# Will this change to a Trainium2 kernel pass its check?

The kernel runs 3 model parts in a row (pythia410, gru, glmedge) on the 8 cores of one Trainium2 chip. It is written with Tile and Bass and kept as a source tree under src/, which a build step joins into one file. The check builds it, runs it in the instruction-level simulator with the race detector on, and compares the outputs with a reference. The source before the change passes.

## The change

~~~diff
--- a/src/gru/cell.py
+++ b/src/gru/cell.py
@@ -2,38 +2,37 @@
 from src.common.types import ACT, ALU, BF16, F32, P
 from src.common.weave import Do
 from src.gru import config as c
-def drive(kit, st, u, blocks):
-    nc, x_t, held = kit.nc, None, None
-    for step in range(c.PAIR):
-        i = c.PAIR * u + step
-        take = ("bank", "g_x_t") if step == 0 else ("bank",)
-        piece = yield Do({"PE": costs.pe(c.ROWS, 8)}, until=(("p_gather", i), "g_first"), take=take)
-        if step == 0:
-            held = piece.slots[1]
-            x_t = kit.new("g_x_t", [P, c.TILES, P], BF16, held)
-        ps = kit.bank(piece.slots[0], [P, c.TILES, c.ROWS], F32)
+def drive(kit, st, i):
+    nc, key = kit.nc, ("p_gather", i)
+    u, s = divmod(i, c.PAIR)
+    piece = yield Do({"PE": costs.pe(c.ROWS, 8)}, until=(key, "g_first"), take=("bank",))
+    ps = kit.bank(piece.slots[0], [P, c.TILES, c.ROWS], F32)
+    rows = kit.exchange.slots[key][0]
+    for j in range(c.TILES):
+        one = nc.tensor.matmul(ps[:, j, :], lhsT=rows[:, j * P : (j + 1) * P], rhs=st.odd[:], start=True, stop=True)
+        kit.exchange.read(key, one)
+    last = yield Do(costs.evac(512), take=("g_x_t",))
+    x_t = kit.new("g_x_t", [P, c.TILES, c.ROWS], BF16, last.slots[0])
+    kit.copy(last.engine, x_t[:], ps[:])
+    kit.give(piece.slots[0])
+    kit.post(("gx", i))
+    piece = yield Do({"PE": costs.pe(c.ROWS, 27)}, until=(("g_in", 2), "g_bias"), take=() if s else ("hold",))
+    if s == 0:
+        st.units[u] = kit.bank(7, [P, 4, c.PAIR, c.ROWS], F32), piece.slots[0]
+    acc = st.units[u][0]
+    for gate in range(3):
+        out = acc[:, gate, s, :]
         for j in range(c.TILES):
-            one = nc.tensor.matmul(ps[:, j, :], lhsT=blocks(i)[:, j * P : (j + 1) * P], rhs=st.odd[:], start=True, stop=True)
-            kit.exchange.read(("p_gather", i), one)
-        last = yield Do(costs.evac(512))
-        kit.copy(last.engine, x_t[:, :, step * c.ROWS : (step + 1) * c.ROWS], ps[:])
-        kit.give(piece.slots[0])
-        kit.post(("gx", i))
-    piece = yield Do({"PE": costs.pe(P, 27)}, until=(("g_in", 2), "g_bias"), take=("hold",))
-    acc = kit.bank(7, [P, 4, c.PAIR, c.ROWS], F32)
-    for gate in range(3):
-        cut = slice(gate * P, (gate + 1) * P)
-        for j in range(c.TILES):
-            first = gate + j == 0
-            nc.tensor.matmul(acc[:, gate, :, :], lhsT=st.w_in[:, gate, j, :], rhs=x_t[:, j, :], start=first, stop=False, skip_group_check=True)
-        nc.tensor.matmul(acc[:, gate, :, :], lhsT=st.bias[:, cut], rhs=kit.consts.first[:], start=False, stop=False, skip_group_check=True)
-    kit.give(held)
-    st.units[u] = acc, piece.slots[0]
-    kit.post(("drive", u))
+            first = s + gate + j == 0
+            nc.tensor.matmul(out, lhsT=st.w_in[:, gate, j, :], rhs=x_t[:, j, :], start=first, stop=False, skip_group_check=True)
+        bias = st.bias[:, gate * P : (gate + 1) * P]
+        nc.tensor.matmul(out, lhsT=bias, rhs=kit.consts.first[:, 0 : c.ROWS], start=False, stop=False, skip_group_check=True)
+    kit.give(*last.slots)
+    kit.post(("drive", i))
 def step(kit, st, i):
     nc = kit.nc
     u, s = divmod(i, c.PAIR)
-    yield Do({"PE": costs.pe(c.ROWS, 24)}, until=(("drive", u), ("g_state", i - 1), ("g_back", 2)))
+    yield Do({"PE": costs.pe(c.ROWS, 24)}, until=(("drive", i), ("g_state", i - 1), ("g_back", 2)))
     acc, hold = st.units[u]
     state = kit.exchange.slots["g_state", i - 1][0] if i else st.first
     for gate in range(3):
--- a/src/gru/plan.py
+++ b/src/gru/plan.py
@@ -14,7 +14,7 @@
     "g_h0_own": (256, 1),
     "g_h0_t": (1024, 1),
     "g_half": (256, 2),
-    "g_x_t": (2048, 1),
+    "g_x_t": (1024, 2),
     "g_gates": (512, 2),
     "g_small": (256, 12),
     "g_new": (128, 2),
--- a/src/schedule.py
+++ b/src/schedule.py
@@ -37,12 +37,11 @@
 def gru(kit):
     st = g_loads.start(kit, 1.0)
     st.states = kit.states
-    blocks = lambda i: kit.exchange.slots["p_gather", i][0]
     for i in range(g.STEPS):
+        kit.spawn(cell.drive(kit, st, i), t.STEP)
         kit.spawn(cell.step(kit, st, i), t.STEP)
     for u in range(g.UNITS):
         rank = t.UNITS[u]
-        kit.spawn(cell.drive(kit, st, u, blocks), t.STEP)
         kit.spawn(tail.residual(kit, st, u), rank)
         kit.spawn(tail.mixed(kit, st, u), rank)
         kit.spawn(tail.mlp(kit, st, u, rank), rank)
@@ -81,7 +80,7 @@
         end = kit.weave.run()
         if REPORT:
             at = kit.weave.posted
-            for name, n in (("x", 10), ("hat_t", 10), ("parts", 10), ("p_out", 10), ("drive", 4), ("g_state", 8), ("g_total", 4), ("e_kt", 6)):
+            for name, n in (("x", 10), ("hat_t", 10), ("parts", 10), ("p_out", 10), ("drive", 8), ("g_state", 8), ("g_total", 4), ("e_kt", 6)):
                 print(f"{name:8}", " ".join(f"{at[name, i]:6.1f}" for i in range(n)))
             print({k: round(at[k]) for k in ("w_qk", "w_v", "qkv", "w_up", "up", "pid", "w_down", ("g_in", 2), ("g_back", 2), "g_up", ("g_down", 1), "e_small", "e_placed", "e_parts", "e_split", "e_final")})
         for entry in kit.weave.log:
~~~

## Review

The diff rewrites drive in src/gru/cell.py from one run per unit to one per step, with the hold slot taken only at the even step. This look reads the whole file to answer: how does step use st.units, the hold slot and the accumulating bank after drive has posted, and who gives the hold slot back?

~~~text
$ cat -n src/gru/cell.py | sed -n '1,80p'
1	from src.common import costs
2	from src.common.types import ACT, ALU, BF16, F32, P
3	from src.common.weave import Do
4	from src.gru import config as c
5	def drive(kit, st, u, blocks):
6	    nc, x_t, held = kit.nc, None, None
7	    for step in range(c.PAIR):
8	        i = c.PAIR * u + step
9	        take = ("bank", "g_x_t") if step == 0 else ("bank",)
10	        piece = yield Do({"PE": costs.pe(c.ROWS, 8)}, until=(("p_gather", i), "g_first"), take=take)
11	        if step == 0:
12	            held = piece.slots[1]
13	            x_t = kit.new("g_x_t", [P, c.TILES, P], BF16, held)
14	        ps = kit.bank(piece.slots[0], [P, c.TILES, c.ROWS], F32)
15	        for j in range(c.TILES):
16	            one = nc.tensor.matmul(ps[:, j, :], lhsT=blocks(i)[:, j * P : (j + 1) * P], rhs=st.odd[:], start=True, stop=True)
17	            kit.exchange.read(("p_gather", i), one)
18	        last = yield Do(costs.evac(512))
19	        kit.copy(last.engine, x_t[:, :, step * c.ROWS : (step + 1) * c.ROWS], ps[:])
20	        kit.give(piece.slots[0])
21	        kit.post(("gx", i))
22	    piece = yield Do({"PE": costs.pe(P, 27)}, until=(("g_in", 2), "g_bias"), take=("hold",))
23	    acc = kit.bank(7, [P, 4, c.PAIR, c.ROWS], F32)
24	    for gate in range(3):
25	        cut = slice(gate * P, (gate + 1) * P)
26	        for j in range(c.TILES):
27	            first = gate + j == 0
28	            nc.tensor.matmul(acc[:, gate, :, :], lhsT=st.w_in[:, gate, j, :], rhs=x_t[:, j, :], start=first, stop=False, skip_group_check=True)
29	        nc.tensor.matmul(acc[:, gate, :, :], lhsT=st.bias[:, cut], rhs=kit.consts.first[:], start=False, stop=False, skip_group_check=True)
30	    kit.give(held)
31	    st.units[u] = acc, piece.slots[0]
32	    kit.post(("drive", u))
33	def step(kit, st, i):
34	    nc = kit.nc
35	    u, s = divmod(i, c.PAIR)
36	    yield Do({"PE": costs.pe(c.ROWS, 24)}, until=(("drive", u), ("g_state", i - 1), ("g_back", 2)))
37	    acc, hold = st.units[u]
38	    state = kit.exchange.slots["g_state", i - 1][0] if i else st.first
39	    for gate in range(3):
40	        for j in range(c.TILES):
41	            last = j == c.TILES - 1
42	            one = nc.tensor.matmul(acc[:, 1 + gate, s, :], lhsT=st.w_back[:, gate, j, :], rhs=state[:, j, :], start=False, stop=last, skip_group_check=True)
43	            if i:
44	                kit.exchange.read(("g_state", i - 1), one)
45	    kit.post(("step", i))
46	    yield Do({"ACT": costs.act(P)})
47	    rz = kit.new("g_gates", [P, 2, c.ROWS], F32)
48	    nc.scalar.activation(rz[:], acc[:, 1:3, s, :], ACT.Tanh, scale=0.5)
49	    reset, inner, fresh, kept, minus, kept_half = (kit.new("g_small", [P, c.ROWS], F32)[:] for _ in range(6))
50	    piece = yield Do({"DVE": 2 * costs.dve(64)})
51	    nc.vector.scalar_tensor_tensor(reset, rz[:, 0, :], 1.0, acc[:, 3, s, :], ALU.add, ALU.mult)
52	    nc.vector.scalar_tensor_tensor(inner, reset, 0.5, acc[:, 0, s, :], ALU.mult, ALU.add)
53	    if s == c.PAIR - 1:
54	        kit.give(hold)
55	    end = piece.end
56	    yield Do({"DVE": costs.dve(32)}, after=end)
57	    nc.vector.scalar_tensor_tensor(kept, rz[:, 1, :], 1.0, st.half[:], ALU.add, ALU.mult)
58	    yield Do({"ACT": costs.act(64)}, after=end)
59	    nc.scalar.activation(fresh, inner, ACT.Tanh)
60	    piece = yield Do({"DVE": 2 * costs.dve(32)}, take=("g_new",))
61	    nc.vector.scalar_tensor_tensor(minus, rz[:, 1, :], 1.0, fresh, ALU.subtract, ALU.mult)
62	    new = kit.new("g_new", [P, c.ROWS], BF16, piece.slots[0])
63	    nc.vector.scalar_tensor_tensor(new[:], minus, -0.5, kept, ALU.mult, ALU.add)
64	    kit.spawn(keep(kit, st, kept, kept_half, minus, piece.end), 0)
65	    if u >= 2 and s == 0:
66	        yield from kit.exchange.observe(("g_mixed", u - 2))
67	    yield from kit.exchange.slices(("g_state", i), new[:], after=piece.end)
68	    kit.give(*piece.slots)
69	def keep(kit, st, kept, kept_half, minus, end):
70	    nc = kit.nc
71	    yield Do({"DVE": 2 * costs.dve(32)}, after=end)
72	    nc.vector.tensor_scalar(kept_half, kept, 0.5, None, ALU.mult)
73	    half = kit.new("g_half", [P, c.ROWS], F32)
74	    nc.vector.scalar_tensor_tensor(half[:], minus, -0.25, kept_half, ALU.mult, ALU.add)
75	    st.half = half
~~~

Lines 36 to 54 show step reads acc and hold from st.units[u], and its odd step gives hold back at line 54. In the diff the odd drive takes no hold and indexes st.units[u] directly, so it may outrun the even drive. This look asks where hold, slots and banks are defined and taken in src/.

~~~text
$ grep -rnE '"hold"|def (bank|new|give|post|copy|spawn)\b|g_x_t|st\.units|"drive"|"gx"|STEP\b|PAIR\b' src
src/gru/config.py:6:PAIR = 2
src/gru/config.py:7:UNITS = STEPS // PAIR
src/gru/tail.py:14:    piece = yield Do({"PE": costs.pe(P, 9)}, until=(("g_state", c.PAIR * u + 1), "g_out", "g_small"), take=("bank",))
src/gru/tail.py:19:        for s in range(c.PAIR):
src/gru/tail.py:20:            kit.exchange.read(("g_state", c.PAIR * u + s), one)
src/gru/cell.py:7:    for step in range(c.PAIR):
src/gru/cell.py:8:        i = c.PAIR * u + step
src/gru/cell.py:9:        take = ("bank", "g_x_t") if step == 0 else ("bank",)
src/gru/cell.py:13:            x_t = kit.new("g_x_t", [P, c.TILES, P], BF16, held)
src/gru/cell.py:21:        kit.post(("gx", i))
src/gru/cell.py:22:    piece = yield Do({"PE": costs.pe(P, 27)}, until=(("g_in", 2), "g_bias"), take=("hold",))
src/gru/cell.py:23:    acc = kit.bank(7, [P, 4, c.PAIR, c.ROWS], F32)
src/gru/cell.py:31:    st.units[u] = acc, piece.slots[0]
src/gru/cell.py:32:    kit.post(("drive", u))
src/gru/cell.py:35:    u, s = divmod(i, c.PAIR)
src/gru/cell.py:36:    yield Do({"PE": costs.pe(c.ROWS, 24)}, until=(("drive", u), ("g_state", i - 1), ("g_back", 2)))
src/gru/cell.py:37:    acc, hold = st.units[u]
src/gru/cell.py:53:    if s == c.PAIR - 1:
src/gru/plan.py:17:    "g_x_t": (2048, 1),
src/gru/plan.py:43:RINGS = {name: ROWS[name][1] for name in ("g_x_t", "g_hat_t", "g_hid", "g_send", "g_o_send", "g_new", "g_res", "g_mid", "g_hat", "g_own")}
src/gru/plan.py:44:RINGS["hold"] = 1
src/schedule.py:42:        kit.spawn(cell.step(kit, st, i), t.STEP)
src/schedule.py:45:        kit.spawn(cell.drive(kit, st, u, blocks), t.STEP)
src/schedule.py:84:            for name, n in (("x", 10), ("hat_t", 10), ("parts", 10), ("p_out", 10), ("drive", 4), ("g_state", 8), ("g_total", 4), ("e_kt", 6)):
src/common/kit.py:16:    def new(self, name, shape, dtype, slot=None):
src/common/kit.py:18:    def bank(self, slot, shape, dtype):
src/common/kit.py:26:    def copy(self, engine, out, src):
src/common/arena.py:18:    def new(self, name, shape, dtype, slot=None):
src/common/banks.py:9:    def new(self, slot, shape, dtype, name="bank"):
src/common/weave.py:33:    def spawn(self, stage, rank, after=START):
src/common/weave.py:36:    def post(self, key, delay=0.0):
src/common/weave.py:38:    def give(self, *slots):
src/memory.py:33:    states = [kit.new("g_state", [P, g.TILES, g.PAIR, g.ROWS], BF16, i) for i in range(2)]
src/tuning.py:4:STEP = -5.0
src/glmedge/loads.py:44:        yield Do({"SLOT": 0.0}, until=(("p_out", b), ("gx", b), *seen))
~~~

The grep printed weave.spawn at src/common/weave.py:33, "hold" as a ring of one at src/gru/plan.py:44, and bank.new at src/common/banks.py:9. This look reads weave.py, which the diff's Do and take lead to, to answer: in what order are stages started, and can a later drive pass an earlier one that waits for hold?

~~~text
$ cat -n src/common/weave.py | sed -n '1,80p'
1	from src.common.costs import handoff
2	from src.tuning import SLACK
3	LATE = 1e9
4	class Moment(float):
5	    def __new__(cls, time, engine=None):
6	        self = super().__new__(cls, time)
7	        self.engine = engine
8	        return self
9	START = Moment(0.0)
10	class Do:
11	    def __init__(self, costs, after=None, until=(), take=()):
12	        self.costs, self.after, self.until, self.take = costs, after, until, take
13	class Piece:
14	    def __init__(self, engine, end, slots):
15	        self.engine, self.end, self.slots = engine, end, slots
16	class Slot:
17	    def __init__(self, ring, index):
18	        self.ring, self.index, self.time = ring, index, START
19	class Shared:
20	    def __init__(self, kit, tile, slot, readers):
21	        self.kit, self.tile, self.slot, self.readers = kit, tile, slot, readers
22	    def done(self):
23	        self.readers -= 1
24	        if not self.readers:
25	            self.kit.give(self.slot)
26	class Task:
27	    def __init__(self, stage, rank, after):
28	        self.stage, self.rank, self.last, self.do = stage, rank, after, None
29	class Weave:
30	    def __init__(self, rings):
31	        self.rings = {name: [Slot(name, i) for i in range(n)] for name, n in rings.items()}
32	        self.free, self.posted, self.tasks, self.now, self.log = {}, {}, [], START, []
33	    def spawn(self, stage, rank, after=START):
34	        self.tasks.append(Task(stage, rank, after))
35	        self._advance(self.tasks[-1], None)
36	    def post(self, key, delay=0.0):
37	        self.posted[key] = Moment(self.now + delay) if delay else self.now
38	    def give(self, *slots):
39	        for slot in slots:
40	            slot.time = self.now
41	            self.rings[slot.ring].append(slot)
42	    def _advance(self, task, value):
43	        try:
44	            task.do = task.stage.send(value)
45	        except StopIteration:
46	            self.tasks.remove(task)
47	    def _start(self, task):
48	        do = task.do
49	        if any(key not in self.posted for key in do.until):
50	            return LATE, "", 0.0
51	        needs = [self.posted[key] for key in do.until] + [task.last if do.after is None else do.after]
52	        for ring in set(do.take):
53	            slots, count = sorted(s.time for s in self.rings[ring]), do.take.count(ring)
54	            if len(slots) < count:
55	                return LATE, "", 0.0
56	            needs.append(slots[count - 1])
57	        starts = []
58	        for engine, us in do.costs.items():
59	            start = max([self.free.get(engine, START)] + [m + handoff(getattr(m, "engine", None), engine) for m in needs])
60	            starts.append((start + us, start, engine, us))
61	        _, start, engine, us = min(starts)
62	        return start, engine, us
63	    def busy(self):
64	        total = {}
65	        for engine, start, end, *_ in self.log:
66	            total[engine] = total.get(engine, 0.0) + end - start
67	        return total
68	    def run(self):
69	        while self.tasks:
70	            starts = [(*self._start(task), i) for i, task in enumerate(self.tasks)]
71	            first = min(starts)[0]
72	            if first >= LATE:
73	                waits = [(t.rank, t.do.costs, [k for k in t.do.until if k not in self.posted], t.do.take) for t in self.tasks]
74	                raise RuntimeError(f"nothing can go on: {waits}")
75	            _, start, i, engine, us = min((self.tasks[i].rank, s, i, e, us) for s, e, us, i in starts if s <= first + SLACK)
76	            task, taken = self.tasks[i], []
77	            for ring in task.do.take:
78	                slot = min(self.rings[ring], key=lambda s: (s.time, s.index))
79	                self.rings[ring].remove(slot)
80	                taken.append(slot)
~~~

Lines 49 to 62 and 75 start a task once its keys are posted and its slots are free, by rank and start time; nothing in them orders two drives. Open hazards: the odd drive before st.units[u]; a bank held while waiting for g_x_t; start of bank 7. This look asks of src/gru/plan.py: what sizes and rings follow g_x_t?

~~~text
$ cat -n src/gru/plan.py | sed -n '1,60p'
1	ROWS = {
2	    "g_in": (6144, 1),
3	    "g_back": (6144, 1),
4	    "p_up_raw": (8192, 1, "g_in", 0),
5	    "g_bias": (1024, 1),
6	    "g_out": (2048, 1),
7	    "g_up": (4096, 1),
8	    "g_down": (4096, 1),
9	    "g_gains": (16, 2),
10	    "g_raw": (512, 1),
11	    "g_bias_up": (512, 1),
12	    "g_bias_o": (256, 1),
13	    "g_odd": (128, 1),
14	    "g_h0_own": (256, 1),
15	    "g_h0_t": (1024, 1),
16	    "g_half": (256, 2),
17	    "g_x_t": (2048, 1),
18	    "g_gates": (512, 2),
19	    "g_small": (256, 12),
20	    "g_new": (128, 2),
21	    "g_o_send": (512, 1),
22	    "g_hat_t": (2048, 1),
23	    "g_hid": (512, 1),
24	    "g_bias_down": (256, 1),
25	    "g_res": (256, 2),
26	    "g_mid": (512, 2),
27	    "g_hat": (256, 2),
28	    "g_own": (256, 2),
29	    "g_ln_stats": (24, 2),
30	    "g_ln_mean": (8, 2),
31	    "g_ln_apart": (4, 2),
32	    "g_ln_square": (4, 2),
33	    "g_ln_spread": (4, 2),
34	    "g_ln_scale": (4, 2),
35	    "g_send": (2048, 1),
36	    "g_h0": (2048, 1, "g_send", 0),
37	    "g_state": (2048, 2),
38	    "g_mixed": (512, 4),
39	    "g_rows": (2048, 2),
40	    "g_scatter": (2048, 2),
41	    "g_final": (2048, 4),
42	}
43	RINGS = {name: ROWS[name][1] for name in ("g_x_t", "g_hat_t", "g_hid", "g_send", "g_o_send", "g_new", "g_res", "g_mid", "g_hat", "g_own")}
44	RINGS["hold"] = 1
~~~

The same grep pointed to bank.new at src/common/banks.py:9, which the diff calls with 7 at the even step, earlier than the old code did for each unit. This look asks: how many bank slots exist beside bank 7?

~~~text
$ cat -n src/common/banks.py | sed -n '1,40p'
1	from contextlib import ExitStack
2	BANK = 2048
3	SHARED = 7
4	HOLD = 7
5	class Banks:
6	    def __init__(self, tc):
7	        self.stack = ExitStack()
8	        self.pool = self.stack.enter_context(tc.psum_pool(name="banks", bufs=1))
9	    def new(self, slot, shape, dtype, name="bank"):
10	        index = slot if isinstance(slot, int) else slot.index
11	        return self.pool.tile(list(shape), dtype, name=f"{name}{index}", offset=index * BANK)
12	    def close(self):
13	        self.stack.close()
~~~

Plan line 17 and the diff give 2048 times 1 and 1024 times 2 bytes, so the same total; banks.py lines 3, 4 and 11 set SHARED and HOLD to 7 and place by index times 2048. The grep of gx pointed to src/glmedge/loads.py:44. This look asks: what is loaded after gx, and what waits would a late gx stop?

~~~text
$ cat -n src/glmedge/loads.py | sed -n '20,70p'
20	    out = [(("e_wq", i), piece([P, 2, 512], lambda i=i: rows("w_q", i // 4)[:, 2 * (i % 4) : 2 * (i % 4) + 2, :])) for i in range(8)]
21	    for n in ("k", "v"):
22	        out += [((f"e_w{n}", h), piece([P, 8, P], lambda n=n, h=h: rows(f"w_{n}", h))) for h in range(2)]
23	    out += [(("e_k", g), piece([P, 4, 2, P], lambda g=g: cache("k_past", 4 * g))) for g in range(6)]
24	    out += [(("e_v", g), piece([P, 4, 2, P], lambda g=g: cache("v_past", 4 * g))) for g in range(6)]
25	    cells = [(n, q) for n in range(2) for q in range(c.HEADS)]
26	    cut = lambda n, q: w("w_o")[q * P : (q + 1) * P, n * 1024 : (n + 1) * 1024]
27	    return out + [(("e_wo", n, q), piece([P, 1024], lambda n=n, q=q: cut(n, q))) for n, q in cells]
28	def start(kit, rank):
29	    ins, stream, st = kit.ins, kit.stream, SimpleNamespace()
30	    kit.spawn(stream.flow(pieces(kit), "e_piece", until=(("g_down", 1),)), rank)
31	    st.gain = kit.new("e_gain", [P, 2, 8], BF16)
32	    gain = lambda h: ins["glmedge_g_a"][h * c.HALF_WIDTH : (h + 1) * c.HALF_WIDTH].rearrange("(p j) -> p j", j=8)
33	    st.cos, sin = (kit.new("e_turn", [c.HALF, c.TURN], BF16) for _ in range(2))
34	    angle = lambda n: ins["glmedge_" + n][0, :].partition_broadcast(c.HALF)
35	    small = [lambda h=h: (st.gain, st.gain[:, h, :], gain(h)) for h in range(2)]
36	    stream.add(rank, "e_small", *small, lambda: (st.cos, st.cos[:], angle("cos")), lambda: (sin, sin[:], angle("sin")), until=(("g_down", 1),))
37	    pickers(kit, st, rank)
38	    kit.spawn(matrices(kit, st, sin), rank)
39	    kit.spawn(more_slots(kit), rank)
40	    return st
41	def more_slots(kit):
42	    for b in range(8):
43	        seen = [("p_sent", b + BUFFERS)] if b + BUFFERS < 10 else []
44	        yield Do({"SLOT": 0.0}, until=(("p_out", b), ("gx", b), *seen))
45	        kit.give(Slot("e_piece", FIRST + b))
46	def matrices(kit, st, sin):
47	    nc, ident = kit.nc, kit.consts.identity
48	    yield Do({"POOL": 2.0}, until=("e_small", "e_pick"))
49	    st.cross = kit.new("e_cross", [c.HALF, c.TURN, 2], F32)
50	    nc.gpsimd.tensor_scalar(st.cross[:, :, 0], sin[:], -1.0, None, ALU.mult)
51	    nc.gpsimd.tensor_copy(st.cross[:, :, 1], sin[:])
52	    st.same = kit.new("e_same", [c.PAIRS, c.HALF], BF16)
53	    ones = kit.consts.ones[0 : c.PAIRS, 0 : c.HALF]
54	    nc.gpsimd.affine_select(st.same[:], ones, [[-c.HEADS, c.HALF]], ALU.is_ge, 0.0, base=0, channel_multiplier=1)
55	    nc.gpsimd.affine_select(st.same[:], st.same[:], [[c.HEADS, c.HALF]], ALU.is_ge, 0.0, base=c.HEADS - 1, channel_multiplier=-1)
56	    yield Do({"DVE": 0.5})
57	    st.pick_x = kit.new("e_pick_x", [c.SEQS, c.HALF], BF16)
58	    nc.vector.tensor_scalar(st.pick_x[:], st.pick[:], 0.25, None, ALU.mult)
59	    st.place = kit.new("e_place", [c.HALF, 3 * c.HALF], BF16)
60	    nc.vector.memset(st.place[:], 0.0)
61	    nc.vector.tensor_copy(st.place[:, c.HALF : 2 * c.HALF], ident[0 : c.HALF, 0 : c.HALF])
62	    kit.post("e_matrices")
63	def pickers(kit, st, rank):
64	    ident = kit.consts.identity
65	    st.pick = kit.new("e_pick", [c.SEQS, c.HALF], BF16)
66	    half = lambda: (st.pick, st.pick[:], ident[0 : c.SEQS, bass.ds(kit.pid % 2 * c.HALF, c.HALF)])
67	    kit.stream.add(rank, "e_pick", half, until=("pid", "c_identity"))
~~~

Lines 41 to 45 hand on one e_piece slot for each of 8 blocks once p_out and gx of that block are posted, and for some blocks p_sent too, so a late gx would hold those slots up. The diff's second open hazard is banks held while drives wait for g_x_t. This look asks of src/schedule.py: in which order are stages spawned?

~~~text
$ cat -n src/schedule.py | sed -n '1,80p'
1	from src import memory
2	from src.common.kit import Kit
3	from src.common.types import BF16, F32, P
4	from src.common.weave import Do
5	from src.glmedge import attend as e_attend
6	from src.glmedge import config as e
7	from src.glmedge import loads as e_loads
8	from src.glmedge import output as e_output
9	from src.glmedge import query
10	from src.gru import cell, tail
11	from src.gru import config as g
12	from src.gru import loads as g_loads
13	from src.pythia410 import attend, hidden, loads, output, project
14	from src.pythia410 import config as p
15	from src import tuning as t
16	REPORT = True
17	def pythia410(kit):
18	    st = loads.start(kit, 0)
19	    for b in range(p.BLOCKS):
20	        rank = t.BLOCK * b
21	        kit.spawn(project.normalize(kit, st, b), rank + t.NORMALIZE)
22	        kit.spawn(project.qkv(kit, st, b), rank + t.QKV)
23	        kit.spawn(hidden.hidden(kit, st, b), rank + t.HIDDEN)
24	        kit.spawn(attend.attend(kit, st, b, rank + t.ATTEND), rank + t.ATTEND)
25	        kit.spawn(output.parts(kit, st, b, rank + t.PARTS), rank + t.PARTS)
26	        kit.spawn(output.own_rows(kit, st, b), rank + t.OWN)
27	        kit.spawn(output.finish(kit, st, b), rank + t.FINISH)
28	def warm_up(kit):
29	    piece = yield Do({"PE": 4.0}, until=("c_ones",), take=("bank",))
30	    acc = kit.bank(piece.slots[0], [P, P], F32)
31	    for i in range(60):
32	        kit.nc.tensor.matmul(acc[:], lhsT=kit.consts.ones[:], rhs=kit.consts.ones[:], start=True, stop=True)
33	    yield Do({"ACT": 0.3})
34	    junk = kit.new("p_mix", [P, P], BF16)
35	    kit.nc.scalar.copy(junk[:], acc[:])
36	    kit.give(*piece.slots)
37	def gru(kit):
38	    st = g_loads.start(kit, 1.0)
39	    st.states = kit.states
40	    blocks = lambda i: kit.exchange.slots["p_gather", i][0]
41	    for i in range(g.STEPS):
42	        kit.spawn(cell.step(kit, st, i), t.STEP)
43	    for u in range(g.UNITS):
44	        rank = t.UNITS[u]
45	        kit.spawn(cell.drive(kit, st, u, blocks), t.STEP)
46	        kit.spawn(tail.residual(kit, st, u), rank)
47	        kit.spawn(tail.mixed(kit, st, u), rank)
48	        kit.spawn(tail.mlp(kit, st, u, rank), rank)
49	def glmedge(kit):
50	    st = e_loads.start(kit, t.GLM - 10)
51	    st.kt = {}
52	    kit.spawn(query.blank(kit, st), t.GLM)
53	    for n in range(e.HALF // 4):
54	        kit.spawn(e_attend.flip_keys(kit, st, n), t.GLM)
55	    x = lambda: kit.exchange.slots["g_final", 0][0][0 : e.SEQS, :]
56	    def front():
57	        yield from query.normalize(kit, st, x, (("g_final", 0), "e_matrices", "e_pick"))
58	        yield from query.project(kit, st)
59	        heads = yield from query.turn(kit, st)
60	        yield from query.place(kit, st, heads)
61	        weight = yield from e_attend.weights(kit, st)
62	        mix_t = yield from e_attend.mix(kit, st, weight)
63	        yield from e_output.parts(kit, st, mix_t, x, t.GLM)
64	        yield from e_output.finish(kit, st)
65	    kit.spawn(front(), t.GLM)
66	def run(tc, ins, outs):
67	    kit = Kit(tc, ins, outs, memory.ROWS, memory.RINGS)
68	    kit.sum_rows = [kit.new("c_sum", [P, 32], BF16) for _ in range(2)]
69	    kit.sum_rows_whole = [kit.new("c_whole", [P, 32], BF16) for _ in range(2)]
70	    kit.mean_of_pieces, sixteen = kit.new("c_mean", [P, P], F32), kit.new("c_sixteen", [P, 16], BF16)
71	    with kit.exchange.opened(memory.swapped(kit)), tc.manual_schedule():
72	        kit.spawn(kit.consts.stage(), -20.0)
73	        kit.spawn(kit.consts.row_sum("c_halves", p.OWN, 0.5, [(kit.sum_rows[0], 0), (kit.sum_rows[1], 16)]), 4)
74	        kit.spawn(kit.consts.row_sum("c_wholes", g.OWN, 1.0, [(kit.sum_rows_whole[0], 0), (kit.sum_rows_whole[1], 16), (sixteen, 0)]), 14)
75	        kit.spawn(kit.consts.piece_mean(kit.mean_of_pieces, sixteen), 15)
76	        kit.spawn(kit.find_core(), 0.15)
77	        kit.spawn(warm_up(kit), 0.0)
78	        pythia410(kit)
79	        gru(kit)
80	        glmedge(kit)
~~~

Schedule lines 41 to 45 spawn drives by unit and pass one rank, and gathers come per block. A new hazard: start=True now covers one step of bank 7 while the odd step starts nothing and may write while step reads. This look asks: what do the docs say of start and PSUM banks shared by engines?

~~~text
$ grep -rnE 'start=|pending|has_written|zero region|same bank|PSUM bank|2 ?KB|accumulation group|skip_group_check' docs
(library or docs, not printed)
~~~

docs/trainium-docs/engines/06-advanced-details.md lines 150 to 155 say that on TRN2 start clears the written bits, not the data, of the destination's bank in the 32-partition quadrants that the matmul writes; the even drive writes all partitions of acc, so the odd step overwrites first. docs/trainium-docs/programming-models/02-tile.md line 303 says Tile orders two accesses to one bank within a tensor, unless both are matmuls or PE transposes. Both concern acc. This look reads the loads behind g_in, named in drive's until: what gates g_in and g_back, and how is st.units made?

~~~text
$ cat -n src/gru/loads.py | sed -n '1,70p'
1	from types import SimpleNamespace
2	from src.common import costs, fold
3	from src.common.types import ALU, BF16, F32, P
4	from src.common.weave import Do
5	from src.gru import config as c
6	R, Z, N = 0, 1, 2
7	def gates(kit, name, src, order):
8	    out = kit.new(name, [P, 3, c.TILES, P], BF16)
9	    cut = lambda gate: src[:, kit.own(gate * c.WIDTH, P)].rearrange("(j p) n -> p j n", p=P)
10	    return out, [lambda i=i, gate=gate: (out, out[:, i, :, :], cut(gate)) for i, gate in enumerate(order)]
11	def start(kit, rank):
12	    nc, ins, stream, st = kit.nc, kit.ins, kit.stream, SimpleNamespace(units={}, flipped={}, res={}, mid={})
13	    w = lambda n: ins["gru_" + n][:, :]
14	    v = lambda n: ins["gru_" + n][:]
15	    st.w_in, load = gates(kit, "g_in", w("w_in"), (N, R, Z))
16	    st.w_back, more = gates(kit, "g_back", w("w_back"), (R, Z, N))
17	    st.bias = kit.new("g_bias", [P, 4 * P], BF16)
18	    piece = lambda i, gate: (st.bias, st.bias[0:1, i * P : (i + 1) * P], v("b_in")[kit.own(gate * c.WIDTH, P)].unsqueeze(0))
19	    stream.add(rank + 0.1, "g_bias", *(lambda i=i, gate=gate: piece(i, gate) for i, gate in enumerate((N, R, Z))), until=("pid", "g_zero"))
20	    weights = [(("g_in", i), one) for i, one in enumerate(load)] + [(("g_back", i), one) for i, one in enumerate(more)]
21	    kit.spawn(stream.flow(weights, until=("pid", "up", ("up", "bias"))), rank)
22	    h0, own = kit.new("g_h0", [c.ROWS, c.WIDTH], BF16), kit.new("g_h0_own", [c.ROWS, P], BF16)
23	    stream.add(rank + 0.1, "g_h0", lambda: (h0, h0[:], w("h0")), lambda: (own, own[:], w("h0")[:, kit.own(0, P)]), until=("pid",))
24	    first_state(kit, st, h0, own, rank)
25	    st.w_o = kit.new("g_out", [P, c.TILES, P], BF16)
26	    load = [lambda: (st.w_o, st.w_o[:], w("w_o").rearrange("(j p) n -> p j n", p=P))]
27	    more = [lambda: (st.bias_o, st.bias_o[0:1, :], v("b_o").unsqueeze(0))]
28	    (gain, one), (shift, two) = (stream.column("g_gains", v(n), c.TILES) for n in ("g_m", "b_m"))
29	    raw, three = stream.row("g_raw", [v("b_mup")], c.HIDDEN_TILES * P)
30	    st.bias_down = kit.new("g_bias_down", [P, P], BF16)
31	    pieces = v("b_mdown").rearrange("(c f) -> c f", f=P)[:, None, :].to_broadcast([8, c.OWN, P])
32	    last = lambda: (st.bias_down, st.bias_down[:], pieces)
33	    stream.add(rank + 12, "g_small", *more, *one, *two, *three, last, until=("g_zero",))
34	    st.up = kit.new("g_up", [P, c.TILES, c.HIDDEN_TILES * P], BF16)
35	    up, ups = (lambda t: lambda j: t[:, j, :])(st.up), w("w_mup").rearrange("(p j) n -> p j n", j=c.TILES)
36	    st.down, downs = stream.deep("g_down", w("w_mdown"), c.HIDDEN_TILES, c.WIDTH)
37	    weights = [("g_out", load[0])] + [(("g_up_raw", j), lambda j=j: (st.up, st.up[:, j : j + 4, :], ups[:, j : j + 4, :])) for j in (0, 4)]
38	    kit.spawn(stream.flow(weights + [(("g_down", i), one) for i, one in enumerate(downs)]), rank + 12)
39	    st.bias_up = kit.new("g_bias_up", [P, c.HIDDEN_TILES * P], BF16)
40	    raws = (("g_up_raw", 0), ("g_up_raw", 4), "g_small")
41	    kit.spawn(fold.bias(kit, "g_up", st.bias_up, up, shift, raw[:], raws), rank + 12)
42	    kit.spawn(fold.scale(kit, "g_up", up, up, gain, (("g_up", "bias"),)), rank + 12)
43	    return st
44	def first_state(kit, st, h0, own, rank):
45	    nc, ident = kit.nc, kit.consts.identity
46	    st.half = kit.new("g_half", [P, c.ROWS], F32)
47	    st.odd = kit.new("g_odd", [P, c.ROWS], BF16)
48	    def zero():
49	        yield Do({"POOL": 1.0})
50	        nc.gpsimd.memset(st.bias[:], 0.0)
51	        st.bias_o = kit.new("g_bias_o", [P, P], BF16)
52	        nc.gpsimd.memset(st.bias_o[:], 0.0)
53	        kit.post("g_zero")
54	    def turn():
55	        yield Do({"POOL": 0.3}, until=("c_ones",))
56	        ones = kit.consts.ones[:, 0 : c.ROWS]
57	        nc.gpsimd.affine_select(st.odd[:], ones, [[-2, c.ROWS]], ALU.is_equal, 0.0, base=-1, channel_multiplier=1)
58	        kit.post("g_first")
59	        piece = yield Do({"PE": costs.pe(c.ROWS, 9)}, until=("g_h0", "c_identity"), take=("bank", "bank"))
60	        ps, mine = (kit.bank(slot, [P, n, c.ROWS], BF16) for slot, n in zip(piece.slots, (c.TILES, 1)))
61	        for j in range(c.TILES):
62	            nc.tensor.transpose(ps[:, j, :], h0[:, j * P : (j + 1) * P], ident[0 : c.ROWS, 0 : c.ROWS])
63	        nc.tensor.transpose(mine[:, 0, :], own[:], ident[0 : c.ROWS, 0 : c.ROWS])
64	        yield Do({"DVE": costs.dve16(512) + 0.2})
65	        st.first = kit.new("g_h0_t", [P, c.TILES, c.ROWS], BF16)
66	        nc.vector.tensor_copy(st.first[:], ps[:])
67	        nc.vector.tensor_scalar(st.half[:], mine[:, 0, :], 0.5, None, ALU.mult)
68	        kit.give(*piece.slots)
69	        kit.post(("g_state", -1))
70	    kit.spawn(zero(), rank)
~~~

Loads line 12 makes st.units an empty dict, so an odd drive ahead of its even one would meet a missing key, and line 21 gates g_in and g_back on up. The schedule's t names come from src/tuning.py. This look asks: which ranks set the pace of blocks against steps?

~~~text
$ cat -n src/tuning.py | sed -n '1,40p'
1	SLACK = 0.08
2	BLOCK = 10.0
3	NORMALIZE, QKV, HIDDEN, ATTEND, PARTS, OWN, FINISH = -9.0, 6.0, 3.0, -8.0, 10.0, 12.0, 12.0
4	STEP = -5.0
5	UNITS = (25.0, -4.0, 45.0, -4.0)
6	GLM = 82.0
~~~

Tuning gives BLOCK 10.0 and STEP -5.0, so both drives share a rank and start time decides; it prints no pace. The times at which p_gather and g_state are posted, both named in the diff's lines, bear on the pace. This look asks: what delays are posted by slices and gathers, and which costs do Do pieces carry over src/?

~~~text
$ grep -rnE 'delay|post\([^)]*\), |p_gather|_US\b|^[A-Z_]+ = [0-9.]+$|def (pe|act|dve|evac|handoff|slices)|return .*(us|/ ?1000|\* 0\.)|costs\.pe\(' src
src/gru/config.py:1:STEPS = 8
src/gru/config.py:2:ROWS = 64
src/gru/config.py:3:WIDTH = 1024
src/gru/config.py:4:TILES = 8
src/gru/config.py:5:HIDDEN_TILES = 2
src/gru/config.py:6:PAIR = 2
src/gru/config.py:8:OWN = 16
src/gru/tail.py:11:    kit.post(("res", u), costs.LATENCY + 1.0)
src/gru/tail.py:14:    piece = yield Do({"PE": costs.pe(P, 9)}, until=(("g_state", c.PAIR * u + 1), "g_out", "g_small"), take=("bank",))
src/gru/tail.py:48:    piece = yield Do({"PE": costs.pe(P, 9 * n)}, until=("g_up", ("g_up", "bias")), take=("bank",))
src/gru/tail.py:61:    def evacuate(down, slots, cut, after):
src/gru/tail.py:71:        piece = yield Do({"PE": costs.pe(512, n)}, until=(("g_down", 1),), take=("bank", "g_send") if half == 0 else ("bank",), after=end)
src/gru/tail.py:88:    piece = yield Do({"PE": costs.pe(P, 8)}, until=(("g_scatter", u), ("mid", u), "c_wholes"), take=("bank",))
src/gru/cell.py:10:        piece = yield Do({"PE": costs.pe(c.ROWS, 8)}, until=(("p_gather", i), "g_first"), take=take)
src/gru/cell.py:17:            kit.exchange.read(("p_gather", i), one)
src/gru/cell.py:22:    piece = yield Do({"PE": costs.pe(P, 27)}, until=(("g_in", 2), "g_bias"), take=("hold",))
src/gru/cell.py:36:    yield Do({"PE": costs.pe(c.ROWS, 24)}, until=(("drive", u), ("g_state", i - 1), ("g_back", 2)))
src/gru/loads.py:59:        piece = yield Do({"PE": costs.pe(c.ROWS, 9)}, until=("g_h0", "c_identity"), take=("bank", "bank"))
src/schedule.py:40:    blocks = lambda i: kit.exchange.slots["p_gather", i][0]
src/common/costs.py:1:def handoff(source, target):
src/common/costs.py:5:def pe(columns, times=1):
src/common/costs.py:7:def act(n):
src/common/costs.py:8:    return 0.17 + n * 0.00083
src/common/costs.py:9:def dve(n):
src/common/costs.py:10:    return 0.14 + n * 0.00107
src/common/costs.py:11:def dve16(n, mode=2):
src/common/costs.py:12:    return 0.14 + n * 0.00107 / mode
src/common/costs.py:14:    return 0.3 + n * 0.0018
src/common/costs.py:16:SEND = 0.08
src/common/costs.py:18:MARGIN = 2.5
src/common/costs.py:19:ISSUE_OWN = 0.8
src/common/costs.py:22:def evac(n, bits=32):
src/common/flip.py:5:    piece = yield Do({"PE": costs.pe(n, 8)}, until=(*until, "c_identity"), after=after, take=("bank", *take))
src/common/norm.py:4:CHUNK = 512
src/common/arena.py:3:ALIGN = 32
src/common/banks.py:2:BANK = 2048
src/common/banks.py:3:SHARED = 7
src/common/banks.py:4:HOLD = 7
src/common/stream.py:4:RING = 12
src/common/stream.py:5:DEPTH = 2
(105 lines in all)
~~~

The grep listed rates but neither the gather interval nor the state delay, so hold order stays open. A further hazard: receiving g_state at an even step no longer implies that the peer read the odd step's p_gather. This look asks: where are p_gather sent and observed, and does any reuse of its rows lean on g_state?

~~~text
$ grep -rnE 'p_gather|p_sent|observe\(|BUFFERS|LATENCY|def (read|slices|opened|whole|gather)|g_state|st\.observed' src
src/gru/tail.py:11:    kit.post(("res", u), costs.LATENCY + 1.0)
src/gru/tail.py:14:    piece = yield Do({"PE": costs.pe(P, 9)}, until=(("g_state", c.PAIR * u + 1), "g_out", "g_small"), take=("bank",))
src/gru/tail.py:20:            kit.exchange.read(("g_state", c.PAIR * u + s), one)
src/gru/tail.py:82:        yield from kit.exchange.observe(("g_final", u - 2))
src/gru/cell.py:10:        piece = yield Do({"PE": costs.pe(c.ROWS, 8)}, until=(("p_gather", i), "g_first"), take=take)
src/gru/cell.py:17:            kit.exchange.read(("p_gather", i), one)
src/gru/cell.py:36:    yield Do({"PE": costs.pe(c.ROWS, 24)}, until=(("drive", u), ("g_state", i - 1), ("g_back", 2)))
src/gru/cell.py:38:    state = kit.exchange.slots["g_state", i - 1][0] if i else st.first
src/gru/cell.py:44:                kit.exchange.read(("g_state", i - 1), one)
src/gru/cell.py:66:        yield from kit.exchange.observe(("g_mixed", u - 2))
src/gru/cell.py:67:    yield from kit.exchange.slices(("g_state", i), new[:], after=piece.end)
src/gru/plan.py:37:    "g_state": (2048, 2),
src/gru/loads.py:69:        kit.post(("g_state", -1))
src/schedule.py:40:    blocks = lambda i: kit.exchange.slots["p_gather", i][0]
src/schedule.py:84:            for name, n in (("x", 10), ("hat_t", 10), ("parts", 10), ("p_out", 10), ("drive", 4), ("g_state", 8), ("g_total", 4), ("e_kt", 6)):
src/common/costs.py:17:ISSUE, LATENCY, RATE = 0.47, 2.2, 230_000.0
src/common/stream.py:30:        self.kit.post(key, costs.LATENCY + late)
src/common/stream.py:34:            after = Moment(max(self.ends[-DEPTH], self.ends[-1] - costs.LATENCY))
src/common/stream.py:44:            self.ends.append(last.end + costs.LATENCY)
src/common/stream.py:45:            self.kit.post(key, costs.LATENCY + costs.MARGIN)
src/common/exchange.py:9:    def opened(self, rows):
src/common/exchange.py:24:    def observe(self, key):
src/common/exchange.py:28:    def read(self, key, *instructions):
src/common/exchange.py:33:    def gather(self, key, src, after=None, until=()):
src/common/exchange.py:36:    def slices(self, key, src, after=None, until=()):
src/memory.py:32:    rows += [(("p_gather", b), wide("p_gather", b)) for b in range(p.BLOCKS)]
src/memory.py:33:    states = [kit.new("g_state", [P, g.TILES, g.PAIR, g.ROWS], BF16, i) for i in range(2)]
src/memory.py:34:    rows += [(("g_state", i), states[i // 2 % 2][:, :, i % 2, :]) for i in range(g.STEPS)]
src/pythia410/output.py:7:BUFFERS = plan.ROWS["p_scatter"][1]
src/pythia410/output.py:33:    if b >= BUFFERS:
src/pythia410/output.py:34:        yield from kit.exchange.observe(("p_gather", b - BUFFERS))
src/pythia410/output.py:37:    kit.post(("p_sent", b))
src/pythia410/output.py:42:    last = yield Do({"POOL": costs.pool(P)}, after=Moment(piece.end + costs.LATENCY), until=("p_bias_sum",), take=("p_own_xb",))
src/pythia410/output.py:49:    nc, key = kit.nc, ("p_gather", b)
src/pythia410/output.py:63:    kit.post(("stored", b), costs.LATENCY)
src/pythia410/plan.py:40:    "p_gather": (2048, 10),
src/glmedge/plan.py:29:    "e_more": (2048, 8, "p_gather", 0),
src/glmedge/loads.py:7:from src.pythia410.output import BUFFERS
src/glmedge/loads.py:43:        seen = [("p_sent", b + BUFFERS)] if b + BUFFERS < 10 else []
~~~

The last grep answered that p_gather has ten rows in src/pythia410/plan.py:40 for its blocks, shared only with e_more in the printed lines, and that g_state slots reuse after g_mixed is observed at src/gru/cell.py:66. The gather interval stayed unread, so the order of odd drive and hold remains open. Does the changed kernel pass the check?

## Verdict

1. The change drives each step alone: x_t is 1024 bytes in two slots, and the even drive takes hold and opens bank 7. 2. Before, one drive took hold, wrote both halves and then set st.units (cell.py:22-32). 3. Size: plan.py:17 gave 2048 times 1, now 1024 times 2; the total is the same. 4. Start: by 06-advanced-details.md lines 150-155 the even drive's first matmul, which writes all partitions of acc, clears the written bits of bank 7, so the odd step's first write overwrites if the even drive ran first. 5. Odd writes beside the even step's reads share one tile; 02-tile.md line 303 serializes that pair. 6. gx is still posted after the reading matmuls, so loads.py:41-45 keeps its order. 7. The risk that weighs most is open: weave.py:49-62 and 75 do not order drives. If an odd drive reaches its third piece before the odd step of the earlier unit gives hold (cell.py:53-54), it finds no st.units entry, a build error. That needs steps nearly two gathers late. Steps have rank -5 (tuning.py:4), so they likely keep pace; the gather interval and the state delay were not read. 8. Also open: a drive now keeps a bank while waiting for g_x_t; step takes no bank, so hold likely still comes free. 9. The shared counts inside exchange.py were not read. Weighed as open, passing is likelier.

Forecast: passes.

## The check

~~~text
tile_stack_pythia410_gru_glmedge.py: 39 modules, 1701 lines
Relative error of output 0 in the simulator: 3.591e-03
Relative error of output 1 in the simulator: 4.843e-03
Relative error of output 2 in the simulator: 6.028e-03
1 passed
~~~

## What the pass rests on

The run answered that the changed kernel passes, with output errors of at most 6.028e-03. The order of drives against steps had stayed open, and the diff's REPORT line in src/schedule.py prints drive and g_state times. This look asks: when was each drive posted, and how does that stand against each g_state?

~~~text
$ grep -rnE '^(x|parts|p_out|drive|g_state|g_total) |g_in|g_back' check.log
(not printed)
~~~

The log shows drive 1 posted at 63.5, after g_state 0 at 57.7. So for step 1 the wait on its own drive decides when it starts, and without it the odd columns of gate 0 would be read before they are written. This look asks: where does the library check reads of unwritten bytes?

~~~text
$ grep -rnE 'uninitialized|uninitialised|potentially conflicting|has_written|never written|read before' lib/concourse
(library or docs, not printed)
~~~

The grep pointed to check_uninitialized_reads, on by default, in lib/concourse/timeline_sim.py line 176 and lib/concourse/bass_interp_rust.pyi line 453, but not to the code that checks. Does an odd step that waits on the even drive read gate 0 of its own half of bank 7 unwritten?

The wait on ("drive", i) in step of src/gru/cell.py keeps an odd step from starting before its own half of acc is driven. With the key of the even drive, step 1 can start once g_state 0 is posted at 57.7, while drive 1 was posted at 63.5. Its matmuls write gates 1 to 3 of that half, but gate 0 comes from drive alone. The DVE instruction that makes inner then reads acc[:, 0, 1, :] before any write through this tile, and the simulator should stop on an uninitialized read.

~~~diff
--- a/src/gru/cell.py
+++ b/src/gru/cell.py
@@ -32,7 +32,7 @@
 def step(kit, st, i):
     nc = kit.nc
     u, s = divmod(i, c.PAIR)
-    yield Do({"PE": costs.pe(c.ROWS, 24)}, until=(("drive", i), ("g_state", i - 1), ("g_back", 2)))
+    yield Do({"PE": costs.pe(c.ROWS, 24)}, until=(("drive", i - s), ("g_state", i - 1), ("g_back", 2)))
     acc, hold = st.units[u]
     state = kit.exchange.slots["g_state", i - 1][0] if i else st.first
     for gate in range(3):
~~~

Bad read: the build should pass, and the simulator should stop at the DVE read of acc[:, 0, 1, :] in step 1 of unit 0, likely reported as uninitialized PSUM in the bank7 tile.

~~~text
tile_stack_pythia410_gru_glmedge.py: 39 modules, 1701 lines
E   concourse.bass_interp.WorkerFailure: Worker process crashed during simulation: 1 (exit code 1)
E   Worker 1 raised RuntimeError: Attempt to read data for psum tensor bank7_1209 (id: 54) accessed memory that's uninitialized [len(self.mem_ids) = 238]
E   caused by RuntimeError: in instruction I-1483: OpDebugInfo(OpDebugInfoData { op_name: None, tensorizer_id: None, filename: Some("tile_stack_pythia410_gru_glmedge.py"), lineno: Some(995), bass_funcname: Some("gru_cell__step"), kernel_name: Some("test_tile_stack_pythia410_gru_glmedge:timed_kernel"), 
1 failed
~~~

## Why

In src/gru/cell.py the changed drive posts ("drive", i) after issuing its matmuls into step i's half of acc, the bank 7 tile, and step i waits on that key. That version passed. With step's key alone changed to the even drive's, the build went through and the simulator stopped on an uninitialized read of bank7_1209 in gru_cell__step. Step writes gates 1 to 3 of its half and reads gate 0, which drive alone writes; the message itself names neither the gate nor the step number. No run isolates the order of even and odd drives, the single start or the two g_x_t slots. In these runs the kernel passed when each step's key covered its own half of acc, and failed when the odd steps' key covered the even half alone.

Read before the verdict: src/gru/cell.py:1-80, src/common/weave.py:1-80, src/gru/plan.py:1-60, src/common/banks.py:1-40, src/glmedge/loads.py:20-70, src/schedule.py:1-80, src/gru/loads.py:1-70, src/tuning.py:1-40.
